# Will this change to a Trainium2 kernel pass its check?

The kernel runs 4 model parts in a row (lintf, samvit, mingru, tinystar) on the 8 cores of one Trainium2 chip. It is written with Tile and Bass and kept as a source tree under src/, which a build step joins into one file. The check builds it, runs it in the instruction-level simulator with the race detector on, and compares the outputs with a reference. The source before the change passes.

## The change

~~~diff
--- a/src/common/gelu.py
+++ b/src/common/gelu.py
@@ -1,19 +1,26 @@
 from src.common.isa import FN
 PER_BANK = 4
+def up(p, bank, tiles, rows, xT, w, units, ready):
+    deep = xT.shape[1]
+    for n, j in enumerate(tiles):
+        for k in range(deep):
+            lane = p.pe.after(ready, bank.free)
+            last = n == len(tiles) - 1 and k == deep - 1
+            m = (lane if last else lane.quiet).matmul(bank.ap[:, n * rows : (n + 1) * rows], w[:, k, units[j]], xT[:, k, :], start=k == 0, stop=k == deep - 1)
+    return m
+def gelu(p, hid, bank, tiles, cols, bias, m):
+    rows, marks = hid.shape[2], []
+    for n, j in enumerate(tiles):
+        marks.append(p.act.after(m).activation(hid[:, j, :], bank.ap[:, n * rows : (n + 1) * rows], FN.Gelu_apprx_tanh, bias=cols[:, bias + j : bias + j + 1]))
+    bank.free = marks[-1]
+    return marks
 def up_gelu(p, hid, xT, w, cols, bias, ring, ready, landed, per_bank=PER_BANK, units=None):
-    tiles, rows, deep = hid.shape[1], hid.shape[2], xT.shape[1]
+    tiles = hid.shape[1]
     units = units or [slice(j * 128, j * 128 + 128) for j in range(tiles)]
     marks = []
     for g in range(0, tiles, per_bank):
-        bank = p.bank[ring[(g // per_bank) % len(ring)]]
-        mine = range(g, min(g + per_bank, tiles))
-        for j in mine:
-            for k in range(deep):
-                lane = p.pe.after(ready, landed[g // per_bank], bank.free)
-                last = j == mine[-1] and k == deep - 1
-                m = (lane if last else lane.quiet).matmul(bank.ap[:, (j - g) * rows : (j - g + 1) * rows], w[:, k, units[j]], xT[:, k, :], start=k == 0, stop=k == deep - 1)
-        for j in mine:
-            marks.append(p.act.after(m).activation(hid[:, j, :], bank.ap[:, (j - g) * rows : (j - g + 1) * rows], FN.Gelu_apprx_tanh, bias=cols[:, bias + j : bias + j + 1]))
-        bank.free = marks[-1]
+        bank, mine = p.bank[ring[(g // per_bank) % len(ring)]], range(g, min(g + per_bank, tiles))
+        m = up(p, bank, mine, hid.shape[2], xT, w, units, [ready, landed[g // per_bank]])
+        marks += gelu(p, hid, bank, mine, cols, bias, m)
     return marks
 
--- a/src/lintf/mlp.py
+++ b/src/lintf/mlp.py
@@ -1,6 +1,6 @@
 from concourse import bass
 from src.common import exchange
-from src.common.gelu import up_gelu
+from src.common.gelu import gelu, up, up_gelu
 from src.common.isa import ALU, FN
 from src.common.mm import bias_row, chain
 from src.common.norm import centred, statistics
@@ -9,7 +9,7 @@
 from src.common.warm import pace, spin
 from src.lintf import config as C
 from src.lintf.mix import ALL, RESIDUAL
-PARTS = (4, 3)
+PARTS = (4, 1)
 def norm(p, x1, gap):
     t, cols, bank = p.t, p.t("l.cols"), p.bank[RESIDUAL]
     root = statistics(p, bank.ap, [ALL], t("stat"), t("mean"), t("root")[:, 0:1], C.EPS, x1)
@@ -29,13 +29,29 @@
         p.bank[b].free = m
         marks.append(m)
     return marks
-def product(p, slot, there):
-    t, part = p.t, p.bank[PARTS[slot]]
+def rows_of(p, slot):
+    return p.t("l.h2s")[:, slot, :].rearrange("p (k r) -> p k r", k=4)
+def product(p, there):
+    t, part = p.t, p.bank[PARTS[0]]
     landed = [p.stream.mark("l.up")] * 2
-    xT = t("l.h2s")[:, slot, :].rearrange("p (k r) -> p k r", k=4)
-    hid = up_gelu(p, t("l.hid")[:, slot, :, :], xT, t("l.up"), t("l.cols"), C.BIAS_UP, (0, 1), there, landed, units=hidden(8))
-    steps = [(t("l.hid")[:, slot, j, :], t("l.down")[:, j, :], hid[j], p.stream.mark(f"l.down{j // 4}")) for j in range(8)]
+    hid = up_gelu(p, t("l.hid"), rows_of(p, 0), t("l.up"), t("l.cols"), C.BIAS_UP, (0, 1), there, landed, units=hidden(8))
+    steps = [(t("l.hid")[:, j, :], t("l.down")[:, j, :], hid[j], p.stream.mark(f"l.down{j // 4}")) for j in range(8)]
     return chain(p, part.ap, steps, part.free)
+class Rest:
+    def __init__(self, p, there):
+        self.p, self.there, self.ups, self.hid = p, there, [], []
+    def up(self, half, bank):
+        p = self.p
+        tiles = range(4 * half, 4 * half + 4)
+        m = up(p, p.bank[bank], tiles, 128, rows_of(p, 1), p.t("l.up"), hidden(8), [self.there, p.stream.mark("l.up")])
+        self.ups.append((bank, tiles, m))
+    def gelu(self):
+        for bank, tiles, m in self.ups:
+            self.hid += gelu(self.p, self.p.t("l.rest"), self.p.bank[bank], tiles, self.p.t("l.cols"), C.BIAS_UP, m)
+    def down(self, half):
+        p, part = self.p, self.p.bank[PARTS[1]]
+        steps = [(p.t("l.rest")[:, j, :], p.t("l.down")[:, j, :], self.hid[j], p.stream.mark(f"l.down{half}")) for j in range(4 * half, 4 * half + 4)]
+        return chain(p, part.ap, steps, None if half else part.free, part="next" if half else "first")
 def stage(p, x1, gap, behind):
     t, bank = p.t, p.bank[RESIDUAL]
     spin(p, 2, 2)
@@ -47,14 +63,13 @@
     behind()
     spin(p, 2, 2)
     pace(p, 2, 3, t("l.xn"), h2)
-    return [product(p, slot, there[slot]) for slot in range(2)]
-def send(p, slot, side, part):
+    return product(p, there[0]), Rest(p, there[1])
+def share(p, slot, side, part):
     t, bank = p.t, p.bank[PARTS[slot]]
     own = 1 - side if slot == 0 else side
     residual = t("l.x1z")[:, bass.ds(own, 1), :].rearrange("p a n -> p (a n)")
     bank.free = p.dve.after(part, p.residual, p.empty).tensor_tensor(t("l.q")[:, slot, :], bank.ap, residual, ALU.add)
-    (sent,) = exchange.swap(p, (f"q{slot}", t("l.qfar")[:, slot, :], t("l.q")[:, slot, :], bank.free))
-    return sent, [sent.there, bank.free]
+    return f"q{slot}", t("l.qfar")[:, slot, :], t("l.q")[:, slot, :], bank.free
 def output(p, slot, ready):
     t, s = p.t, slice(slot, slot + 1)
     return p.dve.after(ready).tensor_tensor(t("l.y")[:, s, :], t("l.q")[:, s, :], t("l.qfar")[:, s, :], ALU.add)
--- a/src/lintf/plan.py
+++ b/src/lintf/plan.py
@@ -6,14 +6,17 @@
         ("l.wide_a", (2, 512), BF16),
         ("l.wide_m", (2, 512), BF16),
         ("l.bup", (128, 8), BF16),
-        ("l.cols", (128, 24), F32),
         ("l.rows", (5, 512), BF16),
     ]),
-    *pack("w1", 0, (A, M), [
+    *pack("const", 4480, (A, SAMVIT), [("l.cols", (128, 24), F32)]),
+    *pack("w1", 0, (A, A), [
         ("l.wk", (128, 4, 512), BF16),
         ("l.wv", (128, 4, 512), BF16),
         ("l.wq", (128, 4, 512), BF16),
         ("l.wo", (128, 4, 512), BF16),
+    ]),
+    *pack("w1", 14336, (M, SAMVIT), [("l.rest", (128, 8, 128), BF16)]),
+    *pack("w1", 16384, (A, SAMVIT), [
         ("l.up", (128, 4, 1024), BF16),
         ("l.down", (128, 8, 512), BF16),
     ]),
@@ -21,7 +24,7 @@
         ("l.q", (128, 2, 512), BF16),
         ("l.y", (128, 2, 512), BF16),
     ]),
-    *pack("w1", 36864, (A, M), [("l.x1z", (128, 2, 512), F32)]),
+    *pack("w4", 9216, (A, SAMVIT), [("l.x1z", (128, 2, 512), F32)]),
     *pack("act", 0, (A, M), [
         ("l.x", (128, 512), BF16),
         ("l.xn", (128, 512), BF16),
@@ -37,7 +40,7 @@
         ("l.mix", (128, 8, 64), BF16),
         ("l.mT", (128, 4, 128), BF16),
         ("l.h2T", (128, 4, 128), BF16),
-        ("l.hid", (128, 2, 8, 128), BF16),
+        ("l.hid", (128, 8, 128), BF16),
     ]),
 ]
 
--- a/src/mingru/mlp.py
+++ b/src/mingru/mlp.py
@@ -14,19 +14,20 @@
     t, bank = p.t, p.bank[RESIDUAL]
     steps = [(k, *step) for k in range(4) for step in ((t("m.y1")[:, tile(k)], t("m.order")), bias_col(p, t("m.rows"), 0, tile(k), C.ROWS))]
     return onto_tiles(p, rows_of(p, 0), steps, [y1, bank.free])
-def stage(p, trail):
+def stage(p, trail, other):
     t, rows, bank = p.t, C.ROWS, p.bank[RESIDUAL]
     x1, h2T = rows_of(p, 0), t("m.h2")[:, 0, :]
     steps = [(r, t("m.gT")[:, r, :]) for r in range(8)]
     m = turned_product(p, bank, t("m.wo"), steps, rows, 4, [trail.there, p.stream.mark("m.wo")], onto=True, pitch=C.BOTH)
     sq = p.act.after(m).activation(t("m.sq"), x1, FN.Square)
-    spin(p, 1, 2)
+    spin(p, 5, 2)
     gain = t("m.cols")[:, C.GAIN_M : C.GAIN_M + 4]
     h2 = rms_norm(p, h2T.rearrange("p (k r) -> p k r", k=4), x1, t("m.sq"), gain, (t("m.xg"), t("m.root")), C.EPS, p.bank[0], sq)
     p.act.engine.preload_act_table(FN.Silu)
     (far,) = exchange.swap(p, ("m_h2", t("m.h2")[:, 1, :], h2T, h2))
     p.stream.through("t.wq1", after=far.here)
-    spin(p, 1, 3)
+    send = other()
+    spin(p, 5, 3)
     hid, both = [], t("m.h2").rearrange("p s (k r) -> p s k r", k=4)
     for c, (gb, ub) in enumerate(RING):
         for b, w in ((gb, t("m.gate")), (ub, t("m.up"))):
@@ -40,12 +41,12 @@
     steps = [(j, t("m.hid")[:, j, :], hid[j // HALF], p.stream.mark("m.down")) for j in range(2 * HALF)]
     m = turned_product(p, bank, t("m.down"), steps, C.BOTH, 4, onto=True)
     share = p.dve.after(m).tensor_copy(t("m.pT"), rows_of(p, 1))
-    (swapped,) = exchange.swap(p, ("m_p", t("m.far"), t("m.pT").rearrange("p k r -> p (k r)"), share))
+    swapped, later = exchange.swap(p, ("m_p", t("m.far"), t("m.pT").rearrange("p k r -> p (k r)"), share), send)
     p.stream.through("t.down", after=swapped.here)
     other = t("m.far").rearrange("p (k r) -> p k r", k=4)
     parts = [p.dve.after(swapped.there, share).tensor_tensor(t("m.yT")[:, :, s], x1[:, :, s], other[:, :, s], ALU.add) for s in (slice(0, C.CRIT), slice(C.CRIT, rows))]
     bank.free = parts[1]
-    return parts[0]
+    return parts[0], [later.there, send[-1]]
 def output(p):
     t, bank = p.t, p.bank[1]
     m = rows_again(p, bank, t("m.yT"), p.bank[RESIDUAL].free)
--- a/src/mingru/plan.py
+++ b/src/mingru/plan.py
@@ -19,8 +19,8 @@
     *pack("w1", 0, ("m_scan", M), [
         ("m.gate", (128, 4, 768), BF16),
         ("m.up", (128, 4, 768), BF16),
-        ("m.down", (128, 6, 512), BF16),
     ]),
+    *pack("w2", 14336, ("m_scan", M), [("m.down", (128, 6, 512), BF16)]),
     *pack("act", 0, (A, T), [("m.y1", (64, 768), BF16)]),
     *pack("act", 2048, (A, M), [
         ("m.xq", (128, 4, 40), BF16),
--- a/src/samvit/attend.py
+++ b/src/samvit/attend.py
@@ -54,8 +54,6 @@
     v = p.dve.after(v).tensor_copy(t("s.v"), vb.ap[:, 0:384].rearrange("p (h f) -> p h f", h=6))
     vb.free = v
     return [q, k], v
-def stage(p, rows, gap):
-    hT = norm(p, rows)
-    gap()
-    return project(p, hT)
+def stage(p, rows):
+    return project(p, norm(p, rows))
 
--- a/src/samvit/mlp.py
+++ b/src/samvit/mlp.py
@@ -21,14 +21,14 @@
     t = p.t
     other = t("s.other").rearrange("p (k r) -> p k r", k=3)
     return [chain(p, out, [(other[:, k, :], t("s.far")[:, k, C.COLS[c]]) for k in range(3)], [heads.there, p.stream.mark("s.far")], part="next") for c, out in enumerate(halves(p, RESIDUAL))]
-def norm(p, x1):
+def norm(p, x1, rest):
     t, cols = p.t, p.t("s.cols")
     row = p.pairs[RESIDUAL][:, :, :].rearrange("p a f -> p (a f)")[:, 0:768]
     root, shift, negated = (t("root")[:, i : i + 1] for i in range(3))
     m = statistics(p, row, C.COLS, t("stat"), t("mean"), root, C.EPS, x1, negated)
     xn = centred_halves(p, t("s.xn"), p.pairs[RESIDUAL][:, :, :], t("mean"), root, negated, shift, m)
-    spin(p, 4, 2, after=p.steps[0])
-    spin(p, 4, 2, after=p.steps[1])
+    rest.up(0, 7)
+    spin(p, 4, 1, after=p.steps[1])
     turned = turn(p, t("s.xn"), (6, 0), (SIX[4:6], SIX[0:4]), xn)
     marks = []
     for lane, bank, m0, tiles in ((p.dve, 0, turned[1], range(0, 4)), (p.act, 6, turned[0], range(4, 6))):
@@ -37,19 +37,19 @@
                        C.column(cols, C.TILES_M, k, C.GAIN_M), C.column(cols, C.TILES_M, k, C.BIAS_M), m0)
         p.bank[bank].free = m
         marks.append(m)
-    spin(p, 4, 4, after=turned[1])
+    rest.up(1, 5)
     xh = p.act.after(xn).activation(t("s.xh"), row, FN.Copy, scale=0.5)
     p.act.engine.preload_act_table(FN.Gelu_apprx_tanh)
     p.bank[2 * RESIDUAL].free = p.bank[2 * RESIDUAL + 1].free = xh
     return marks, xh
-def stage(p, heads, gap):
+def stage(p, heads, rest):
     t = p.t
     p.stream.unpark("m.vec", "t.vec")
     x1 = projected(p, heads)
-    spin(p, 4, 3)
-    h2, xh = norm(p, x1)
-    gap()
+    spin(p, 4, 2)
+    h2, xh = norm(p, x1, rest)
     hid = up_gelu(p, t("s.hid"), t("s.h2T"), t("s.up"), t("s.cols"), C.BIAS_UP, (0, 1, 6, 7), h2, [p.stream.mark("s.up0", "s.up1", "s.up2")] * 3, units=hidden(12))
+    rest.gelu()
     roots(p)
     sent = []
     for c, out in enumerate(halves(p, PARTIAL)):
--- a/src/schedule.py
+++ b/src/schedule.py
@@ -53,21 +53,18 @@
             s_attend.empty(p)
             p.stream.unpark("s.vec", "s.rows")
             p.stream.through("l.down1", after=states.here)
-            parts = l_mlp.stage(p, l_mix.stage(p, k, states), lambda: s_attend.ahead(p), lambda: s_attend.prepare(p))
+            part, rest = l_mlp.stage(p, l_mix.stage(p, k, states), lambda: s_attend.ahead(p), lambda: s_attend.prepare(p))
             norm.roots(p)
-            rows, ready = l_mlp.send(p, 0, side, parts[0])
+            send = l_mlp.share(p, 0, side, part)
+            (rows,) = exchange.swap(p, send)
             p.stream.through("s.up2", after=rows.here)
-            late = lambda: rest.append(l_mlp.send(p, 1, side, parts[1])[1])
-            rest = []
-            qk, v = s_attend.stage(p, l_mlp.output(p, 0, ready), late)
+            qk, v = s_attend.stage(p, l_mlp.output(p, 0, [rows.there, send[-1]]))
             folds = m_windows.prepare(p)
             mT = s_scores.stage(p, qk, v)
             (heads,) = exchange.swap(p, ("heads", t("s.other"), t("s.mT").rearrange("p j r -> p (j r)"), mT))
             p.stream.through("t.kn1", after=heads.here)
             s_mlp.early(p, mT)
-            own = lambda rank: t("l.y")[:, 1 - rank // 4, :]
-            other_work = lambda: exchange.to_first(p, "y0", [(slots.by_rank(p.gathered["y0"]), own)], l_mlp.output(p, 1, rest))
-            halves, tails = s_mlp.stage(p, heads, other_work)
+            halves, tails = s_mlp.stage(p, heads, rest)
             p.stream.through("m.wo", after=halves.here)
             ready = m_windows.ahead(p)
             piece = m_windows.stage(p, folds, ready, halves.there)
@@ -77,22 +74,25 @@
             y1 = m_windows.rows(p, tails.there)
             t_query.ahead(p)
             p.dve.after(p.stream.mark("t.vec")).tensor_scalar(t("t.eighth"), t("t.rows")[0:2, :], 0.125, None, ALU.mult)
+            rest.down(0)
             t_keys.turn(p, range(0, 5), (4, 5, 6, 7))
-            warm.spin(p, 1, 2)
             g = m_scan.stage(p, pieces, ready)
             norm.roots(p)
             trail = exchange.scatter(p, "trail", t("m.gT"), t("m.g"), g)
             p.stream.through("m.down", after=trail.here)
             m_mlp.early(p, y1)
+            part = rest.down(1)
             t_keys.turn(p, range(5, 12), (3, 4, 5, 6))
-            warm.spin(p, 1, 1)
-            y2 = m_mlp.stage(p, trail)
+            y2, q1 = m_mlp.stage(p, trail, lambda: l_mlp.share(p, 1, side, part))
             t_query.prepare(p, pieces.here)
             q, k, hT = t_query.stage(p, y2)
             outs = [(slots.by_fours(p.gathered[name]), lambda rank, name=name: t("m." + name)) for name in ("y1", "y2")]
             mT = t_attend.stage(p, q, k, hT, lambda: exchange.to_first(p, "y1y2", outs, [y1, m_mlp.output(p)]))
             h2 = t_mlp.project(p, mT)
+            y0 = l_mlp.output(p, 1, q1)
             h2s = exchange.gather(p, "h2s", t("t.h2s"), t("t.h2T").rearrange("p k r -> p (k r)"), h2)
+            own = lambda rank: t("l.y")[:, 1 - rank // 4, :]
+            exchange.to_first(p, "y0", [(slots.by_rank(p.gathered["y0"]), own)], y0)
             for name in p.gathered:
                 p.foreign.append((h2s.here.sem, h2s.here.count, p.gathered[name]))
             t_mlp.rows(p)
@@ -101,10 +101,10 @@
             shares = exchange.scatter(p, "shares", t("t.shares"), t("t.part"), part, "R p (S c) -> S p R c")
             exchange.gather(p, "all", t("t.all"), t("t.y"), t_total.stage(p, shares))
         with tc.If(core == 0):
-            outputs.copy(p, p.outs[0], p.gathered["y0"], 8)
             outputs.copy(p, p.outs[1], p.gathered["y1"], 4)
             n = 8 * m_config.CRIT
             outputs.copy(p, p.outs[2][m_config.LENGTH - n :, :], p.gathered["y2"][:n, :], 3)
             outputs.copy(p, p.outs[2][: m_config.LENGTH - n, :], p.gathered["y2"][n:, :], 7)
+            outputs.copy(p, p.outs[0], p.gathered["y0"], 8)
         nc.scalar.dma_start(out=p.outs[3], in_=t("t.all").rearrange("p s c -> p (s c)"))
 
--- a/src/tinystar/plan.py
+++ b/src/tinystar/plan.py
@@ -14,10 +14,8 @@
         ("t.pick", (12, 96), F32),
         ("t.void", (1, 63), BF16),
     ]),
-    *pack("w4", 0, (FIRST, A), [
-        ("t.kn", (128, 12, 6, 64), BF16),
-        ("t.vn", (128, 12, 6, 64), BF16),
-    ]),
+    *pack("w4", 0, (FIRST, A), [("t.kn", (128, 12, 6, 64), BF16)]),
+    *pack("w4", 9216, ("m_mlp", A), [("t.vn", (128, 12, 6, 64), BF16)]),
     *pack("w4", 18432, ("s_mlp", A), [("t.kT", (128, 12, 3, 128), BF16)]),
     *pack("w1", 36864, ("m_scan", A), [
         ("t.wq", (128, 6, 768), BF16),
~~~

## Review

In which order do the stages of the schedule run?

~~~text
$ cat -n src/schedule.py | sed -n '1,80p'
1	from contextlib import ExitStack
2	from src.common import consts, exchange, norm, outputs, slots, warm
3	from src.common.isa import ALU, FN
4	from src.common.program import Program
5	from src.lintf import attend as l_attend
6	from src.lintf import loads as l_loads
7	from src.lintf import mix as l_mix
8	from src.lintf import mlp as l_mlp
9	from src.lintf import plan as l_plan
10	from src.mingru import config as m_config
11	from src.mingru import loads as m_loads
12	from src.mingru import mlp as m_mlp
13	from src.mingru import plan as m_plan
14	from src.mingru import scan as m_scan
15	from src.mingru import windows as m_windows
16	from src.samvit import attend as s_attend
17	from src.samvit import loads as s_loads
18	from src.samvit import mlp as s_mlp
19	from src.samvit import plan as s_plan
20	from src.samvit import scores as s_scores
21	from src.tinystar import attend as t_attend
22	from src.tinystar import keys as t_keys
23	from src.tinystar import loads as t_loads
24	from src.tinystar import mlp as t_mlp
25	from src.tinystar import plan as t_plan
26	from src.tinystar import query as t_query
27	from src.tinystar import total as t_total
28	PLAN = [*consts.PLAN, *slots.PLAN, *l_plan.PLAN, *s_plan.PLAN, *m_plan.PLAN, *t_plan.PLAN]
29	def fill(p, core):
30	    s_small, s_weights = s_loads.batches(p, core)
31	    m_small, gates, m_wo, m_mlp_weights = m_loads.batches(p)
32	    t_small, keys, values, t_first, t_late = t_loads.batches(p, core)
33	    for small in (s_small, m_small, t_small):
34	        p.stream.park(small)
35	    for batches in (s_weights, gates, keys, m_wo, m_mlp_weights, t_first, values, t_late):
36	        p.stream.add(batches)
37	def run(tc, ins, outs):
38	    with ExitStack() as stack, tc.manual_schedule():
39	        p = Program(tc, ins, outs, PLAN, stack)
40	        t, nc = p.t, p.nc
41	        p.stream.add(l_loads.batches(p))
42	        side = nc.vector.snap(nc.vector.partition_id() // 4)
43	        p.gathered = slots.gathered(p)
44	        with p.section("stack"):
45	            p.stream.through("l.rows2")
46	            core = nc.sync.partition_id()
47	            fill(p, core)
48	            norm.roots(p)
49	            consts.make(p)
50	            nc.gpsimd.remote_dma_hostgen_rebase()
51	            k, mine = l_attend.stage(p)
52	            states = exchange.gather(p, "states", t("l.states"), t("l.mine").rearrange("p j f -> p (j f)"), mine)
53	            s_attend.empty(p)
54	            p.stream.unpark("s.vec", "s.rows")
55	            p.stream.through("l.down1", after=states.here)
56	            parts = l_mlp.stage(p, l_mix.stage(p, k, states), lambda: s_attend.ahead(p), lambda: s_attend.prepare(p))
57	            norm.roots(p)
58	            rows, ready = l_mlp.send(p, 0, side, parts[0])
59	            p.stream.through("s.up2", after=rows.here)
60	            late = lambda: rest.append(l_mlp.send(p, 1, side, parts[1])[1])
61	            rest = []
62	            qk, v = s_attend.stage(p, l_mlp.output(p, 0, ready), late)
63	            folds = m_windows.prepare(p)
64	            mT = s_scores.stage(p, qk, v)
65	            (heads,) = exchange.swap(p, ("heads", t("s.other"), t("s.mT").rearrange("p j r -> p (j r)"), mT))
66	            p.stream.through("t.kn1", after=heads.here)
67	            s_mlp.early(p, mT)
68	            own = lambda rank: t("l.y")[:, 1 - rank // 4, :]
69	            other_work = lambda: exchange.to_first(p, "y0", [(slots.by_rank(p.gathered["y0"]), own)], l_mlp.output(p, 1, rest))
70	            halves, tails = s_mlp.stage(p, heads, other_work)
71	            p.stream.through("m.wo", after=halves.here)
72	            ready = m_windows.ahead(p)
73	            piece = m_windows.stage(p, folds, ready, halves.there)
74	            p.act.engine.preload_act_table(FN.Silu)
75	            pieces = exchange.gather(p, "pieces", t("m.pieces"), t("m.piece").rearrange("p k r -> p (k r)"), piece)
76	            p.stream.through("m.up", after=pieces.here)
77	            y1 = m_windows.rows(p, tails.there)
78	            t_query.ahead(p)
79	            p.dve.after(p.stream.mark("t.vec")).tensor_scalar(t("t.eighth"), t("t.rows")[0:2, :], 0.125, None, ALU.mult)
80	            t_keys.turn(p, range(0, 5), (4, 5, 6, 7))
~~~

Which samvit tiles lie in w1, w2, w4, const and act, and in which spans?

~~~text
$ cat -n src/samvit/plan.py | sed -n '1,46p'
1	from src.common.arena import pack
2	from src.common.isa import BF16, F32
3	FIRST, A, M = "l_attend", "s_attend", "s_mlp"
4	PLAN = [
5	    *pack("const", 7360, (FIRST, M), [
6	        ("s.wide", (4, 768), BF16),
7	        ("s.tall", (6, 128), BF16),
8	        ("s.cols", (128, 66), F32),
9	        ("s.bup", (128, 12), BF16),
10	        ("s.rows", (3, 768), BF16),
11	        ("s.half", (3, 768), BF16),
12	    ]),
13	    *pack("w2", 0, (FIRST, M), [
14	        ("s.wq", (128, 6, 384), BF16),
15	        ("s.wk", (128, 6, 384), BF16),
16	        ("s.wv", (128, 6, 384), BF16),
17	        ("s.own", (128, 3, 768), BF16),
18	        ("s.far", (128, 3, 768), BF16),
19	        ("s.up", (128, 6, 1536), BF16),
20	        ("s.down", (128, 12, 768), BF16),
21	    ]),
22	    *pack("w4", 18432, (FIRST, A), [("s.hank", (128, 6, 224), BF16)]),
23	    *pack("act", 0, (A, M), [
24	        ("s.xn", (128, 768), BF16),
25	        ("s.mT", (128, 3, 128), BF16),
26	    ]),
27	    *pack("act", 4096, (A, M), [
28	        ("s.hT", (128, 6, 128), BF16),
29	        ("s.qT", (128, 3, 128), BF16),
30	        ("s.kT", (128, 3, 128), BF16),
31	        ("s.v", (128, 6, 64), BF16),
32	        ("s.top", (128, 2, 3), F32),
33	        ("s.pr", (128, 2, 3, 128), BF16),
34	        ("s.prT", (128, 2, 3, 128), BF16),
35	    ]),
36	    *pack("act", 11392, (A, A), [
37	        ("s.shifted", (128, 2, 3, 128), F32),
38	        ("s.inverse", (128, 3, 128), F32),
39	    ]),
40	    *pack("act", 11392, (M, M), [
41	        ("s.xh", (128, 768), F32),
42	        ("s.h2T", (128, 6, 128), BF16),
43	        ("s.hid", (128, 12, 128), BF16),
44	        ("s.part", (128, 768), BF16),
45	    ]),
46	]
~~~

The diff moves m.down to w2 at 14336. Which mingru tiles lie around it and in w1, and in which spans?

~~~text
$ cat -n src/mingru/plan.py | sed -n '1,47p'
1	from src.common.arena import pack
2	from src.common.isa import BF16, F32
3	FIRST, A, G, M, T = "l_attend", "m_scan", "m_gates", "m_mlp", "t_attend"
4	PLAN = [
5	    *pack("const", 1024, ("s_attend", M), [
6	        ("m.tall", (6, 128), BF16),
7	        ("m.wide", (1, 512), BF16),
8	        ("m.rows", (1, 512), BF16),
9	        ("m.cols", (128, 15), F32),
10	        ("m.fold", (128, 64), BF16),
11	        ("m.order", (64, 40), BF16),
12	    ]),
13	    *pack("w3", 0, (FIRST, M), [
14	        ("m.wy", (128, 4, 128), BF16),
15	        ("m.wu", (128, 4, 128), BF16),
16	        ("m.wf", (128, 4, 128), BF16),
17	        ("m.wo", (128, 8, 512), BF16),
18	    ]),
19	    *pack("w1", 0, ("m_scan", M), [
20	        ("m.gate", (128, 4, 768), BF16),
21	        ("m.up", (128, 4, 768), BF16),
22	        ("m.down", (128, 6, 512), BF16),
23	    ]),
24	    *pack("act", 0, (A, T), [("m.y1", (64, 768), BF16)]),
25	    *pack("act", 2048, (A, M), [
26	        ("m.xq", (128, 4, 40), BF16),
27	        ("m.sq", (128, 4, 40), BF16),
28	        ("m.xg", (128, 4, 40), F32),
29	        ("m.root", (128, 40), F32),
30	        ("m.piece", (128, 4, 40), BF16),
31	    ]),
32	    *pack("act", 5120, (A, M), [
33	        ("m.th", (128, 320), F32),
34	        ("m.keep", (128, 320), F32),
35	        ("m.feed", (128, 320), F32),
36	        ("m.trail", (128, 320), F32),
37	        ("m.side", (128, 320), F32),
38	        ("m.g", (128, 8, 40), BF16),
39	    ]),
40	    *pack("act", 12288, (A, T), [
41	        ("m.sg", (128, 6, 80), F32),
42	        ("m.hid", (128, 6, 80), BF16),
43	        ("m.pT", (128, 4, 40), BF16),
44	        ("m.yT", (128, 4, 40), BF16),
45	        ("m.y2", (40, 512), BF16),
46	    ]),
47	]
~~~

The diff gives t.vn its own pack at w4 9216 from m_mlp on. Which tinystar tiles share w4, w1, w2 and const with the lintf tiles that now live longer?

~~~text
$ cat -n src/tinystar/plan.py | sed -n '1,62p'
1	from src.common.arena import pack
2	from src.common.isa import BF16, F32
3	FIRST, A, M, S = "l_attend", "t_attend", "t_mlp", "t_sum"
4	PLAN = [
5	    *pack("const", 4608, ("s_attend", S), [
6	        ("t.cols", (128, 40), F32),
7	        ("t.tall", (39, 128), BF16),
8	        ("t.sel", (12, 96), BF16),
9	        ("t.swap", (128, 128), BF16),
10	    ]),
11	    *pack("const", 15616, (FIRST, S), [
12	        ("t.rows", (4, 768), BF16),
13	        ("t.eighth", (2, 768), BF16),
14	        ("t.pick", (12, 96), F32),
15	        ("t.void", (1, 63), BF16),
16	    ]),
17	    *pack("w4", 0, (FIRST, A), [
18	        ("t.kn", (128, 12, 6, 64), BF16),
19	        ("t.vn", (128, 12, 6, 64), BF16),
20	    ]),
21	    *pack("w4", 18432, ("s_mlp", A), [("t.kT", (128, 12, 3, 128), BF16)]),
22	    *pack("w1", 36864, ("m_scan", A), [
23	        ("t.wq", (128, 6, 768), BF16),
24	        ("t.wk", (128, 6, 2, 64), BF16),
25	        ("t.wv", (128, 6, 64), BF16),
26	    ]),
27	    *pack("w2", 20480, ("m_scan", S), [
28	        ("t.wo", (128, 6, 768), BF16),
29	        ("t.up", (128, 6, 384), BF16),
30	        ("t.down", (128, 3, 768), BF16),
31	    ]),
32	    *pack("act", 2048, (A, S), [
33	        ("t.c", (128, 6, 12), F32),
34	        ("t.sq", (128, 6, 12), BF16),
35	        ("t.cg", (128, 6, 12), F32),
36	        ("t.root", (128, 12), F32),
37	        ("t.hT", (128, 6, 12), BF16),
38	        ("t.xb", (128, 6, 12), BF16),
39	        ("t.qT", (128, 6, 12), BF16),
40	        ("t.vnew", (12, 64), BF16),
41	        ("t.top", (128, 3), F32),
42	        ("t.tot", (128, 3), F32),
43	        ("t.inv", (128, 3), F32),
44	        ("t.mT", (128, 6, 12), BF16),
45	        ("t.h2T", (128, 6, 12), BF16),
46	    ]),
47	    *pack("act", 4096, (A, S), [
48	        ("t.qq", (128, 12, 32), BF16),
49	        ("t.mix", (128, 3, 64), BF16),
50	        ("t.x1", (12, 768), BF16),
51	        ("t.hid", (128, 3, 96), BF16),
52	        ("t.res", (128, 6, 12), F32),
53	    ]),
54	    *pack("w2", 0, (A, S), [
55	        ("t.pr", (128, 3, 2, 384), BF16),
56	        ("t.prT", (128, 3, 6, 128), BF16),
57	    ]),
58	    *pack("w2", 9216, (M, S), [
59	        ("t.part", (96, 768), BF16),
60	        ("t.y", (96, 96), BF16),
61	    ]),
62	]
~~~

The schedule's visible part ends at line 80. Where do the rest of the stages stand, and which loads does each through call release?

~~~text
$ cat -n src/schedule.py | sed -n '80,109p'
80	            t_keys.turn(p, range(0, 5), (4, 5, 6, 7))
81	            warm.spin(p, 1, 2)
82	            g = m_scan.stage(p, pieces, ready)
83	            norm.roots(p)
84	            trail = exchange.scatter(p, "trail", t("m.gT"), t("m.g"), g)
85	            p.stream.through("m.down", after=trail.here)
86	            m_mlp.early(p, y1)
87	            t_keys.turn(p, range(5, 12), (3, 4, 5, 6))
88	            warm.spin(p, 1, 1)
89	            y2 = m_mlp.stage(p, trail)
90	            t_query.prepare(p, pieces.here)
91	            q, k, hT = t_query.stage(p, y2)
92	            outs = [(slots.by_fours(p.gathered[name]), lambda rank, name=name: t("m." + name)) for name in ("y1", "y2")]
93	            mT = t_attend.stage(p, q, k, hT, lambda: exchange.to_first(p, "y1y2", outs, [y1, m_mlp.output(p)]))
94	            h2 = t_mlp.project(p, mT)
95	            h2s = exchange.gather(p, "h2s", t("t.h2s"), t("t.h2T").rearrange("p k r -> p (k r)"), h2)
96	            for name in p.gathered:
97	                p.foreign.append((h2s.here.sem, h2s.here.count, p.gathered[name]))
98	            t_mlp.rows(p)
99	            warm.spin(p, 6, 2)
100	            part = t_mlp.stage(p, h2s)
101	            shares = exchange.scatter(p, "shares", t("t.shares"), t("t.part"), part, "R p (S c) -> S p R c")
102	            exchange.gather(p, "all", t("t.all"), t("t.y"), t_total.stage(p, shares))
103	        with tc.If(core == 0):
104	            outputs.copy(p, p.outs[0], p.gathered["y0"], 8)
105	            outputs.copy(p, p.outs[1], p.gathered["y1"], 4)
106	            n = 8 * m_config.CRIT
107	            outputs.copy(p, p.outs[2][m_config.LENGTH - n :, :], p.gathered["y2"][:n, :], 3)
108	            outputs.copy(p, p.outs[2][: m_config.LENGTH - n, :], p.gathered["y2"][n:, :], 7)
109	        nc.scalar.dma_start(out=p.outs[3], in_=t("t.all").rearrange("p s c -> p (s c)"))
~~~

The schedule adds t_loads batches of keys and values into one ordered stream. Which batch writes t.vn, t.wq and t.down?

~~~text
$ cat -n src/tinystar/loads.py | sed -n '1,45p'
1	import numpy as np
2	from concourse import bass
3	from src.common.stream import Batch
4	from src.common.vectors import pieces, plain, tall_loads
5	from src.tinystar import config as C
6	def cache(p, core, name, tile):
7	    src = p.ins[f"tinystar_{name}_past"].rearrange("(m s j) o n e -> m s j (o n) e", m=3, s=8)
8	    batches = []
9	    for m in range(3):
10	        mine = src[m, bass.ds(core, 1), :, :, :].rearrange("s j n e -> (s j) n e")
11	        rows, loads = slice(4 * m, 4 * m + 4), []
12	        for part, first, deep in ((tile[0:64, rows, :, :], 0, 6), (tile[64:128, rows, 0:5, :], 384, 5)):
13	            keys = mine[:, first : first + 64 * deep, :].rearrange("j (p t) e -> p j t e", t=deep)
14	            loads.append((part, keys))
15	        batches.append(Batch(f"t.{name}n{m}", loads))
16	    return batches
17	def selection():
18	    out = np.zeros((8, 12, 96), np.float32)
19	    for r in range(8):
20	        for i in range(12):
21	            out[r, i, 32 * (i // 4) + 4 * r + i % 4] = 1
22	    return out
23	def batches(p, core):
24	    i, t = (lambda n: p.ins["tinystar_" + n]), p.t
25	    def deep(name, src, first, last, to=None):
26	        return Batch(f"t.{to or name}", pieces(t("t." + name), plain(i(src)), first, last, 2))
27	    row = lambda n: i(n).rearrange("(a n) -> a n", a=1)
28	    table = p.nc.inline_tensor(selection(), name="row_selection")
29	    small = [
30	        Batch("t.vec", tall_loads([i(n) for n in C.TALL], t("t.tall")) + [
31	            (t("t.rows")[0:1, :], row("b_o")),
32	            (t("t.rows")[1:2, :], row("b_down")),
33	            (t("t.rows")[2:3, 0:64], row("b_k")),
34	            (t("t.rows")[2:3, 64:128], row("b_k")),
35	            (t("t.rows")[3:4, 0:64], row("b_v")),
36	        ], "scalar"),
37	    ]
38	    keys = [
39	        Batch("t.pick", [(t("t.pick"), table[bass.ds(core, 1), :, :].rearrange("a i n -> (a i) n"))]),
40	        *cache(p, core, "k", t("t.kn")),
41	    ]
42	    values = cache(p, core, "v", t("t.vn"))
43	    new = [Batch("t.wk", [(t("t.wk")[:, :, 0, :], plain(i("w_k")))]), Batch("t.wv", [(t("t.wv"), plain(i("w_v")))])]
44	    return small, keys, values, [deep("wq", "w_q", 0, 4, "wq0"), deep("wq", "w_q", 4, 6, "wq1"), *new], [
45	        deep("wo", "w_o", 0, 6), deep("up", "w_up", 0, 6), Batch("t.down", [(t("t.down"), plain(i("w_down")))])]
~~~

The plan files show no overlap of l.rest (w1 14336 to 16384) or of m.down (w2 14336 to 20480) with tiles still to be read, if old readers are done. The diff places rest.up into banks 7 and 5 inside the samvit norm. Which banks do samvit norm, projected and the down products hold then, and what frees them?

~~~text
$ cat -n src/samvit/mlp.py | sed -n '1,61p'
1	from src.common import exchange
2	from src.common.gelu import up_gelu
3	from src.common.isa import ALU, FN
4	from src.common.mm import bias_row, chain
5	from src.common.norm import centred_halves, roots, statistics
6	from src.common.turn import bf16, scaled, turn
7	from src.common.vectors import SIX, hidden
8	from src.common.warm import spin
9	from src.samvit import config as C
10	RESIDUAL, PARTIAL = 1, 2
11	def halves(p, pair):
12	    return [p.pairs[pair][:, 0, :], p.pairs[pair][:, 1, 0:256]]
13	def early(p, mT):
14	    t, x = p.t, p.t("l.y")[:, 0, :]
15	    for c, out in enumerate(halves(p, RESIDUAL)):
16	        cols = C.COLS[c]
17	        steps = [(t("ident"), x[:, C.CHUNKS[c]]), bias_row(p, t("s.rows"), C.ROW_O, cols, 128)]
18	        steps += [(t("s.mT")[:, k, :], t("s.own")[:, k, cols], mT) for k in range(3)]
19	        chain(p, out, steps, [p.bank[2].free, p.bank[3].free, p.stream.mark("s.own")], part="first")
20	def projected(p, heads):
21	    t = p.t
22	    other = t("s.other").rearrange("p (k r) -> p k r", k=3)
23	    return [chain(p, out, [(other[:, k, :], t("s.far")[:, k, C.COLS[c]]) for k in range(3)], [heads.there, p.stream.mark("s.far")], part="next") for c, out in enumerate(halves(p, RESIDUAL))]
24	def norm(p, x1):
25	    t, cols = p.t, p.t("s.cols")
26	    row = p.pairs[RESIDUAL][:, :, :].rearrange("p a f -> p (a f)")[:, 0:768]
27	    root, shift, negated = (t("root")[:, i : i + 1] for i in range(3))
28	    m = statistics(p, row, C.COLS, t("stat"), t("mean"), root, C.EPS, x1, negated)
29	    xn = centred_halves(p, t("s.xn"), p.pairs[RESIDUAL][:, :, :], t("mean"), root, negated, shift, m)
30	    spin(p, 4, 2, after=p.steps[0])
31	    spin(p, 4, 2, after=p.steps[1])
32	    turned = turn(p, t("s.xn"), (6, 0), (SIX[4:6], SIX[0:4]), xn)
33	    marks = []
34	    for lane, bank, m0, tiles in ((p.dve, 0, turned[1], range(0, 4)), (p.act, 6, turned[0], range(4, 6))):
35	        for n, k in enumerate(tiles):
36	            m = scaled(p, lane, t("s.h2T")[:, k, :], bf16(p.bank[bank])[:, n * 128 : n * 128 + 128],
37	                       C.column(cols, C.TILES_M, k, C.GAIN_M), C.column(cols, C.TILES_M, k, C.BIAS_M), m0)
38	        p.bank[bank].free = m
39	        marks.append(m)
40	    spin(p, 4, 4, after=turned[1])
41	    xh = p.act.after(xn).activation(t("s.xh"), row, FN.Copy, scale=0.5)
42	    p.act.engine.preload_act_table(FN.Gelu_apprx_tanh)
43	    p.bank[2 * RESIDUAL].free = p.bank[2 * RESIDUAL + 1].free = xh
44	    return marks, xh
45	def stage(p, heads, gap):
46	    t = p.t
47	    p.stream.unpark("m.vec", "t.vec")
48	    x1 = projected(p, heads)
49	    spin(p, 4, 3)
50	    h2, xh = norm(p, x1)
51	    gap()
52	    hid = up_gelu(p, t("s.hid"), t("s.h2T"), t("s.up"), t("s.cols"), C.BIAS_UP, (0, 1, 6, 7), h2, [p.stream.mark("s.up0", "s.up1", "s.up2")] * 3, units=hidden(12))
53	    roots(p)
54	    sent = []
55	    for c, out in enumerate(halves(p, PARTIAL)):
56	        steps = [bias_row(p, t("s.half"), C.ROW_DOWN, C.COLS[c], 128)]
57	        steps += [(t("s.hid")[:, j, :], t("s.down")[:, j, C.COLS[c]], hid[j], p.stream.mark(f"s.down{j // 4}")) for j in range(12)]
58	        m = chain(p, out, steps, p.bank[4 + c].free)
59	        m = p.bank[4 + c].free = p.dve.after(m, xh).tensor_tensor(t("s.part")[:, C.COLS[c]], out, t("s.xh")[:, C.COLS[c]], ALU.add)
60	        sent.append(exchange.scatter(p, f"halves{c}", t(f"s.halves{c}"), t("s.part")[:, C.COLS[c]], m, "R (m S j) c -> S (R m j) c", m=4, j=4))
61	    return sent
~~~

Bank 1 becomes the place of the rest's sum from rest.down(0) until share in m_mlp.stage. Which banks do the mingru mlp stages use in that span?

~~~text
$ cat -n src/mingru/mlp.py | sed -n '1,53p'
1	from src.common import exchange
2	from src.common.isa import ALU, FN
3	from src.common.mm import bias_col, chain
4	from src.common.thin import onto_tiles, rms_norm, rows_again, tile, turned_product, view
5	from src.common.turn import bf16
6	from src.common.warm import spin
7	from src.mingru import config as C
8	RESIDUAL = 7
9	RING = ((1, 2), (3, 4))
10	HALF = 3
11	def rows_of(p, who):
12	    return view(p.bank[RESIDUAL], 4, C.BOTH)[:, :, who * C.ROWS : (who + 1) * C.ROWS]
13	def early(p, y1):
14	    t, bank = p.t, p.bank[RESIDUAL]
15	    steps = [(k, *step) for k in range(4) for step in ((t("m.y1")[:, tile(k)], t("m.order")), bias_col(p, t("m.rows"), 0, tile(k), C.ROWS))]
16	    return onto_tiles(p, rows_of(p, 0), steps, [y1, bank.free])
17	def stage(p, trail):
18	    t, rows, bank = p.t, C.ROWS, p.bank[RESIDUAL]
19	    x1, h2T = rows_of(p, 0), t("m.h2")[:, 0, :]
20	    steps = [(r, t("m.gT")[:, r, :]) for r in range(8)]
21	    m = turned_product(p, bank, t("m.wo"), steps, rows, 4, [trail.there, p.stream.mark("m.wo")], onto=True, pitch=C.BOTH)
22	    sq = p.act.after(m).activation(t("m.sq"), x1, FN.Square)
23	    spin(p, 1, 2)
24	    gain = t("m.cols")[:, C.GAIN_M : C.GAIN_M + 4]
25	    h2 = rms_norm(p, h2T.rearrange("p (k r) -> p k r", k=4), x1, t("m.sq"), gain, (t("m.xg"), t("m.root")), C.EPS, p.bank[0], sq)
26	    p.act.engine.preload_act_table(FN.Silu)
27	    (far,) = exchange.swap(p, ("m_h2", t("m.h2")[:, 1, :], h2T, h2))
28	    p.stream.through("t.wq1", after=far.here)
29	    spin(p, 1, 3)
30	    hid, both = [], t("m.h2").rearrange("p s (k r) -> p s k r", k=4)
31	    for c, (gb, ub) in enumerate(RING):
32	        for b, w in ((gb, t("m.gate")), (ub, t("m.up"))):
33	            for n in range(HALF):
34	                cols = slice(n * C.BOTH, (n + 1) * C.BOTH)
35	                m = chain(p, p.bank[b].ap[:, cols], [(w[:, k, tile(HALF * c + n)], both[:, :, k, :]) for k in range(4)], [h2, far.there, p.stream.mark("m.gate", "m.up"), p.bank[b].free])
36	            if b == gb:
37	                g = p.act.after(m).activation(t("m.sg")[:, HALF * c : HALF * c + HALF, :], view(p.bank[gb], HALF, C.BOTH), FN.Silu)
38	        hid.append(p.dve.after(m, g).tensor_tensor(t("m.hid")[:, HALF * c : HALF * c + HALF, :], view(p.bank[ub], HALF, C.BOTH), t("m.sg")[:, HALF * c : HALF * c + HALF, :], ALU.mult))
39	        p.bank[gb].free, p.bank[ub].free = g, hid[-1]
40	    steps = [(j, t("m.hid")[:, j, :], hid[j // HALF], p.stream.mark("m.down")) for j in range(2 * HALF)]
41	    m = turned_product(p, bank, t("m.down"), steps, C.BOTH, 4, onto=True)
42	    share = p.dve.after(m).tensor_copy(t("m.pT"), rows_of(p, 1))
43	    (swapped,) = exchange.swap(p, ("m_p", t("m.far"), t("m.pT").rearrange("p k r -> p (k r)"), share))
44	    p.stream.through("t.down", after=swapped.here)
45	    other = t("m.far").rearrange("p (k r) -> p k r", k=4)
46	    parts = [p.dve.after(swapped.there, share).tensor_tensor(t("m.yT")[:, :, s], x1[:, :, s], other[:, :, s], ALU.add) for s in (slice(0, C.CRIT), slice(C.CRIT, rows))]
47	    bank.free = parts[1]
48	    return parts[0]
49	def output(p):
50	    t, bank = p.t, p.bank[1]
51	    m = rows_again(p, bank, t("m.yT"), p.bank[RESIDUAL].free)
52	    bank.free = p.act.after(m).copy(t("m.y2"), bf16(bank, C.ROWS)[:, 0:512])
53	    return bank.free
~~~

Loads of t.vn come after those of m.down, t.wq and t.wk, released by m_p.here. rest.up fills banks 7 and 5 during the samvit norm. What do the scores leave in banks 5 and 7, and is each bank's free set?

~~~text
$ cat -n src/samvit/scores.py | sed -n '1,48p'
1	from src.common.isa import ALU, FN, X
2	from src.common.turn import bf16
3	from src.common.warm import spin
4	from src.samvit.attend import EVEN, ODD
5	MIX, SUMS = 7, 3
6	def scores(p, par, qk):
7	    t, lo, bank = p.t, par * 64, p.bank[(EVEN, ODD)[par]]
8	    for j in range(3):
9	        lane = p.pe.after(qk)
10	        m = (lane if j == 2 else lane.quiet).matmul(bank.ap[:, j * 128 : j * 128 + 128], t("s.qT")[lo : lo + 64, j, :], t("s.kT")[lo : lo + 64, j, :], start=False, stop=True, skip_group_check=True)
11	    return m
12	def weights(p, par, m):
13	    t, bank = p.t, p.bank[(EVEN, ODD)[par]]
14	    s = bank.ap[:, 0:384].rearrange("p (j r) -> p j r", j=3)
15	    top, shifted = t("s.top")[:, par, :], t("s.shifted")[:, par, :, :]
16	    m = p.dve.after(m).tensor_reduce(top, s, X, ALU.max)
17	    m = bank.free = p.dve.after(m).tensor_tensor(shifted, s, top.rearrange("p (j a) -> p j a", a=1).to_broadcast([128, 3, 128]), ALU.subtract)
18	    return p.act.after(m).activation(t("s.pr")[:, par, :, :], shifted, FN.Exp)
19	def turned(p, par, m):
20	    t, bank = p.t, p.bank[par]
21	    dst = bf16(bank)[:, 0:384].rearrange("p (j r) -> p j r", j=3)
22	    for j in range(3):
23	        lane = p.pe.after(m, bank.free)
24	        k = (lane if j == 2 else lane.quiet).transpose(dst[:, j, :], t("s.pr")[:, par, j, :], t("ident"))
25	    bank.free = p.dve.after(k).tensor_copy(t("s.prT")[:, par, :, :], dst) if par == 0 else p.act.after(k).copy(t("s.prT")[:, par, :, :], dst)
26	    return bank.free
27	def stage(p, qk, v):
28	    t = p.t
29	    raw = [scores(p, par, qk) for par in range(2)]
30	    spin(p, 4, 3)
31	    raised = [weights(p, par, raw[par]) for par in range(2)]
32	    ready = [turned(p, par, raised[par]) for par in range(2)]
33	    spin(p, 4, 1)
34	    ones, marks = t("ones").to_broadcast([128, 64]), []
35	    for name in (SUMS, MIX):
36	        out = p.bank[name].ap[:, 0:384].rearrange("p (j r) -> p j r", j=3)
37	        for par in range(2):
38	            for j in range(3):
39	                lane = p.pe.after(ready[par], v, p.bank[name].free)
40	                a = ones if name == SUMS else t("s.v")[:, 2 * j + par, :]
41	                last = par == 1 and j == 2
42	                m = (lane if last else lane.quiet).matmul(out[par * 64 : par * 64 + 64, j, :], a, t("s.prT")[:, par, j, :], start=True, stop=True)
43	        marks.append(m)
44	    inverse, view = t("s.inverse"), lambda b: p.bank[b].ap[:, 0:384].rearrange("p (j r) -> p j r", j=3)
45	    m = p.bank[SUMS].free = p.act.after(marks[0]).activation(inverse, view(SUMS), FN.Ln)
46	    m = p.act.after(m).activation(inverse, inverse, FN.Exp, scale=-1.0)
47	    p.bank[MIX].free = p.dve.after(marks[1], m).tensor_tensor(t("s.mT"), view(MIX), inverse, ALU.mult)
48	    return p.bank[MIX].free
~~~

mlp.py line 25 passes bank 0 to rms_norm. Does rms_norm in src/common/thin.py set the bank's free mark after its last read?

~~~text
$ cat -n src/common/thin.py | sed -n '1,60p'
1	from src.common.isa import ALU
2	from src.common.mm import chain
3	from src.common.norm import root_of
4	from src.common.turn import bf16
5	def tile(k):
6	    return slice(128 * k, 128 * k + 128)
7	def view(bank, tiles, rows):
8	    return bank.ap[:, 0 : tiles * rows].rearrange("p (k r) -> p k r", k=tiles)
9	def turned_product(p, bank, w, steps, rows, tiles, ready=None, onto=False, pitch=None):
10	    pitch = pitch or rows
11	    for i, (k, x, *marks) in enumerate(steps):
12	        for j in range(tiles):
13	            last = i == len(steps) - 1 and j == tiles - 1
14	            lane = p.pe.after(ready, marks, None if onto else bank.free)
15	            m = (lane if last else lane.quiet).matmul(
16	                bank.ap[:, j * pitch : j * pitch + rows], w[:, k, tile(j)], x,
17	                start=i == 0 and j == 0 and not onto, stop=last, skip_group_check=True)
18	    return m
19	def onto_tiles(p, out, steps, ready):
20	    for i, (k, a, b) in enumerate(steps):
21	        lane = p.pe.after(ready)
22	        m = (lane if i == len(steps) - 1 else lane.quiet).matmul(out[:, k, :], a, b, start=i == 0, stop=True, skip_group_check=True)
23	    return m
24	def sums(p, bank, parts, ready):
25	    ones = p.t("ones").to_broadcast([128, 128])
26	    return chain(p, bank.ap[:, 0 : parts[0].shape[-1]], [(ones, x) for x in parts], [ready, bank.free])
27	def over_tiles(x, tiles):
28	    rows = x.shape[-1]
29	    return x.rearrange("p (a r) -> p a r", a=1).to_broadcast([128, tiles, rows])
30	def over_rows(columns, rows):
31	    tiles = columns.shape[-1]
32	    return columns.rearrange("p (k a) -> p k a", a=1).to_broadcast([128, tiles, rows])
33	def rms_norm(p, out, x, sq, gain, room, eps, bank, ready):
34	    scaled, root = room
35	    tiles, rows = x.shape[1], x.shape[2]
36	    m = sums(p, bank, [sq[:, k, :] for k in range(tiles)], ready)
37	    g = p.dve.after(ready).tensor_tensor(scaled, x, over_rows(gain, rows), ALU.mult)
38	    m = bank.free = root_of(p, root, bank.ap[:, 0:rows], 1.0 / (128 * tiles), eps, m)
39	    return p.dve.after(g, m).tensor_tensor(out, scaled, over_tiles(root, tiles), ALU.mult)
40	def layer_norm(p, out, x, xb, order, gain, bias, room, eps, bank, ready, x_ready=None):
41	    centred, sq, scaled, root = room
42	    tiles, rows, n = x.shape[1], x.shape[2], 128 * len(order)
43	    m = sums(p, bank, [xb[:, k, :] for k in order], ready)
44	    mean = over_tiles(bank.ap[:, 0:rows], tiles)
45	    c = p.dve.after(m, ready, x_ready).scalar_tensor_tensor(centred, mean, -1.0 / n, x, ALU.mult, ALU.add)
46	    bank.free = c
47	    m = p.dve.after(c).tensor_tensor(sq, centred, centred, ALU.mult)
48	    m = sums(p, bank, [sq[:, k, :] for k in order], m)
49	    parts = [(0, tiles)] + ([(tiles, len(order))] if len(order) > tiles else [])
50	    for a, b in parts:
51	        g = p.dve.after(c).tensor_tensor(scaled[:, a:b, :], centred[:, 0 : b - a, :], over_rows(gain[:, a:b], rows), ALU.mult)
52	    m = bank.free = root_of(p, root, bank.ap[:, 0:rows], 1.0 / n, eps, m)
53	    m = p.dve.after(g, m).tensor_tensor(scaled, scaled, over_tiles(root, len(order)), ALU.mult)
54	    return p.dve.after(m).tensor_tensor(out, scaled, over_rows(bias, rows), ALU.add)
55	def rows_again(p, bank, src, ready):
56	    dst, tiles = bf16(bank, src.shape[-1]), src.shape[1]
57	    for k in range(tiles):
58	        lane = p.pe.after(ready, bank.free)
59	        m = (lane if k == tiles - 1 else lane.quiet).transpose(dst[:, tile(k)], src[:, k, :], p.t("ident"))
60	    return m
~~~

windows.py is the stage between the samvit down products and rest.down(0). What do m_windows.rows and ahead read from, which banks do they use, and what frees bank 1?

~~~text
$ cat -n src/mingru/windows.py | sed -n '1,32p'
1	from src.common.isa import ALU
2	from src.common.mm import chain
3	from src.common.thin import rms_norm, view
4	from src.common.vectors import FOUR, columns
5	from src.mingru import config as C
6	N = C.OWN
7	def prepare(p):
8	    t, ident = p.t, p.t("ident")
9	    p.pool.after(p.empty).tensor_tensor(t("m.fold"), ident[:, 0:64], ident[:, 64:128], ALU.add)
10	    p.pool.tensor_copy(t("m.order")[:, 0 : C.CRIT], ident[:N, C.REST : C.ROWS])
11	    return p.pool.tensor_copy(t("m.order")[:, C.CRIT : C.ROWS], ident[:N, 0 : C.REST])
12	def ahead(p):
13	    t, cols = p.t, p.t("m.cols")
14	    m = columns(p, cols[:, 0 : C.SHIFTED], [(t("m.tall"), [slice(0, 128)]), (t("m.wide"), FOUR)], 2, p.stream.mark("m.vec"), p.act)
15	    return p.pool.after(m).tensor_scalar(cols[:, C.SHIFTED : C.SHIFTED + 1], cols[:, C.BIAS_F : C.BIAS_F + 1], C.SHIFT, 0.5, ALU.add, ALU.mult)
16	def stage(p, folds, ready, halves):
17	    t, bank = p.t, p.bank[0]
18	    out = view(bank, 4, C.ROWS)
19	    for k, s in enumerate(FOUR):
20	        lane = p.pe.after(folds, halves, bank.free)
21	        m = (lane if k == 3 else lane.quiet).matmul(out[:, k, :], t("s.halves0")[:, s], t("m.fold")[:, 0 : C.ROWS], start=True, stop=True)
22	    bank.free = x = p.dve.after(m).tensor_copy(t("m.xq"), out)
23	    sq = p.dve.after(x).tensor_tensor(t("m.sq"), t("m.xq"), t("m.xq"), ALU.mult)
24	    gain = t("m.cols")[:, C.GAIN_A : C.GAIN_A + 8 : 2]
25	    return rms_norm(p, t("m.piece"), t("m.xq"), t("m.sq"), gain, (t("m.xg"), t("m.root")), C.EPS, p.bank[1], [sq, ready])
26	def rows(p, tails):
27	    t, fold, low, high = p.t, p.t("m.fold"), p.bank[2], p.bank[3]
28	    a = chain(p, low.ap[:N, :], [(fold, t("s.halves0"))], low.free)
29	    b = chain(p, high.ap[:N, 0:256], [(fold, t("s.halves1"))], [tails, high.free])
30	    low.free = p.dve.after(a).tensor_copy(t("m.y1")[:, 0:512], low.ap[:N, :])
31	    high.free = p.act.after(b).copy(t("m.y1")[:, 512:768], high.ap[:N, 0:256])
32	    return [low.free, high.free]
~~~

windows.py line 25 gives bank 1 to rms_norm, and thin.py line 38 sets that bank's free after its last read, so rest.down(0) waits. scores.py lines 17 and 47 free banks 5 and 7. The body of keys.turn, of root_of and tinystar/attend.py were not read and stay open. Does the changed kernel pass?

## Verdict

1. The change defers the second lintf half: up in the samvit norm, down around the scan, q1 with m_p, y0 after h2s.
2. Memory, w1: l.rest (w1 14336 to 16384) lies above m.up, which ends at 2 x 6144 = 12288, and below l.up at 16384.
3. Memory, w4: l.x1z (w4 9216 to 13312) meets t.vn only; its load follows m_p.here (mingru/mlp.py 44), and the m_p share follows the q1 read on DVE.
4. Memory, w2: m.down (w2 14336 to 20480) ends where t.wo begins; its load waits for trail.here, after s.own and s.far were used.
5. Memory, const: l.cols (const 4480 to 4576) ends before t.cols at 4608.
6. Banks 5 and 7: scores.py 17 and 47 free them; up_gelu's three groups use 0, 1, 6; rest.gelu frees 5 and 7 before the partial products.
7. Bank 1 is freed by rms_norm (windows.py 25, thin.py 38) before rest.down(0). It then holds the sum; spins moved to 5, rms_norm in the mingru mlp uses 0, and share frees 1 before the gate chain waits on it.
8. Open, weighed small: keys.turn's body and tinystar/attend.py. Likely passes.

Forecast: passes.

## The check

~~~text
tile_stack_lintf_samvit_mingru_tinystar.py: 46 modules, 1737 lines
Relative error of output 0 in the simulator: 3.418e-03
Relative error of output 1 in the simulator: 4.462e-03
Relative error of output 2 in the simulator: 5.450e-03
Relative error of output 3 in the simulator: 6.437e-03
1 passed
~~~

## What the pass rests on

The check passed with all four outputs below 0.7 percent relative error, so the prediction held. Bank 1 now carries the lintf sum up to the first gate product, the closest reuse found. Does the kernel still pass if share no longer hands its mark to bank 1, with slot 0 left as it was?

In src/lintf/mlp.py, share reads the down sum of slot 1 out of bank 1 on DVE and leaves its mark in bank.free. The first gate product in src/mingru/mlp.py writes bank 1 on PE after waiting for that mark. Its other waits are h2, which DVE raises before share, the peer's far.there, and weight loads; none follows the q1 read. Without the mark PE may overwrite the bank while DVE still has to read it, so the race detector should stop the run.

~~~diff
--- a/src/lintf/mlp.py
+++ b/src/lintf/mlp.py
@@ -68,8 +68,9 @@
     t, bank = p.t, p.bank[PARTS[slot]]
     own = 1 - side if slot == 0 else side
     residual = t("l.x1z")[:, bass.ds(own, 1), :].rearrange("p a n -> p (a n)")
-    bank.free = p.dve.after(part, p.residual, p.empty).tensor_tensor(t("l.q")[:, slot, :], bank.ap, residual, ALU.add)
-    return f"q{slot}", t("l.qfar")[:, slot, :], t("l.q")[:, slot, :], bank.free
+    m = p.dve.after(part, p.residual, p.empty).tensor_tensor(t("l.q")[:, slot, :], bank.ap, residual, ALU.add)
+    bank.free = m if slot == 0 else bank.free
+    return f"q{slot}", t("l.qfar")[:, slot, :], t("l.q")[:, slot, :], m
 def output(p, slot, ready):
     t, s = p.t, slice(slot, slot + 1)
     return p.dve.after(ready).tensor_tensor(t("l.y")[:, s, :], t("l.q")[:, s, :], t("l.qfar")[:, s, :], ALU.add)
~~~

A PSUM bank conflict is likely on bank 1, between the DVE tensor_tensor of share in src/lintf/mlp.py and the PE gate matmul reached from src/mingru/mlp.py line 36.

~~~text
tile_stack_lintf_samvit_mingru_tinystar.py: 46 modules, 1738 lines
E   concourse.bass_interp.WorkerRaceCondition: Worker process crashed during simulation: 1 (exit code 1), 2 (exit code 1), 3 (exit code 1), 4 (exit code 1), 5 (exit code 1), 8 (exit code 1)
E   Worker 1 raised bass_rust.PsumBankConflict: PSUM bank conflict (core 0): PE WRITE(pair0) and the earlier DVE READ(pair0) both use PSUM bank 1, partitions 0-31, and nothing orders them: the earlier instruction is DVE instruction #75 and engine PE is only synchronized with DVE instructions through #74. Two engines may not access one 2048-byte PSUM bank within the same 32-partition quadrant at the same time, reads included and whether or not their bytes overlap (here partitions 0-127 on DVE and 0-127 on PE): the bank is one single-ported RAM per partition and the hardware does not arbitrate. On trn2 the NEFF runs to completion and NRT reports TRAINIUM_NC_ERROR_TYPE_PSUM_COLLISION (NRT_EXEC_COMPLETED_WITH_ERR, code 1004), a colliding read can return corrupted data and a colliding Activation or DVE write is mostly dropped; measured for every pairing of a PE write, an Activation read or write and a DVE read or write in one block, clean across quadrants and across banks. Order the two with a semaphore wait, or put them on different banks. (neuron-cc's scheduler fences such pairs, in a p
E   Prior Instruction I-3167 : DVE TensorTensor out=[dt.bfloat16@timed_kernel/l.q_1194_set+512:[[1024, 128], [1, 512]]] in=[dt.float32@pair0_set+512:[[1024, 128], [1, 512]], dt.float32@timed_kernel/l.x1z_278_set:R[DVE_tmp_6297][[1024, 128], [1, 512]]] op=AluOpType.add  update:S[lane_dve]++1 layer=timed_kernel
E   Current Instruction I-3175 :  PE Matmult wait:S[load6]>=48 out=[dt.float32@pair0_set+512:[[1024, 128], [1, 80]]] in=[dt.bfloat16@timed_kernel/m.h2_2718_set:[[320, 128], [160, 2], [1, 40]], dt.bfloat16@timed_kernel/m.gate_147_set:[[3072, 128], [1, 128]]] start_tensor_calc=True stop_tensor_calc=False tile_size=(128, 128) tile_position=(0, 0)  layer=timed_kernel
E   Prior READ AP: PhysicalAccessPattern(ap=[[1024, 128], [1, 512]], offset=512, dtype=dt.float32, dynamic_ap_info=None, memref='pair0', memsetref='pair0_set', shape_register=None, bass_ap=None)
E   Current WRITE AP: PhysicalAccessPattern(ap=[[1024, 128], [1, 80]], offset=512, dtype=dt.float32, dynamic_ap_info=None, memref='pair0', memsetref='pair0_set', shape_register=None, bass_ap=None)
E   Prior Instruction Traceback:
E     File "test_sim_stack_lintf_samvit_mingru_tinystar.py", line 1161, in test_tile_stack_lintf_samvit_mingru_tinystar
E       _rtest()
E     File "test_sim_stack_lintf_samvit_mingru_tinystar.py", line 867, in test_tile_stack_lintf_samvit_mingru_tinystar
E       _ret = tile_stack_lintf_samvit_mingru_tinystar_kernel(tc, ins, outs)
E     File "src/main.py:18, in tile_stack_lintf_samvit_mingru_tinystar_kernel
E       schedule__run(tc, ins, outs)
E     File "src/schedule.py:86, in schedule__run
E       y2, q1 = mingru_mlp__stage(p, trail, lambda: lintf_mlp__share(p, 1, side, part))
E     File "src/mingru/mlp.py:29, in mingru_mlp__stage
E       send = other()
E     File "src/schedule.py:86, in <lambda>
E       y2, q1 = mingru_mlp__stage(p, trail, lambda: lintf_mlp__share(p, 1, side, part))
E     File "src/lintf/mlp.py:71, in lintf_mlp__share
E       m = p.dve.after(part, p.residual, p.empty).tensor_tensor(t("l.q")[:, slot, :], bank.ap, residual, common_isa__ALU.add)
E     File "src/common/lanes.py:38, in <lambda>
E       return lambda *args, **how: self.issue(op, True, args, how)
E     File "src/common/lanes.py:30, in issue
E       inst = getattr(self.engine, op)(*args, **how)
E   Current Instruction Traceback:
E     File "test_sim_stack_lintf_samvit_mingru_tinystar.py", line 1161, in test_tile_stack_lintf_samvit_mingru_tinystar
E       _rtest()
E     File "test_sim_stack_lintf_samvit_mingru_tinystar.py", line 867, in test_tile_stack_lintf_samvit_mingru_tinystar
E       _ret = tile_stack_lintf_samvit_mingru_tinystar_kernel(tc, ins, outs)
E     File "src/main.py:18, in tile_stack_lintf_samvit_mingru_tinystar_kernel
E       schedule__run(tc, ins, outs)
E     File "src/schedule.py:86, in schedule__run
E       y2, q1 = mingru_mlp__stage(p, trail, lambda: lintf_mlp__share(p, 1, side, part))
E     File "src/mingru/mlp.py:36, in mingru_mlp__stage
E       m = common_mm__chain(p, p.bank[b].ap[:, cols], [(w[:, k, common_thin__tile(mingru_mlp__HALF * c + n)], both[:, :, k, :]) for k in range(4)], [h2, far.there, p.stream.mark("m.gate", "m.up"), p.bank[b].free])
E     File "src/common/mm.py:5, in common_mm__chain
E       m = (lane if last else lane.quiet).matmul(out, a, b, start=part != "next" and i == 0, stop=last, skip_group_check=part is not None)
E     File "src/common/lanes.py:9, in <lambda>
E       return lambda *args, **how: self.lane.issue(op, False, args, how)
E     File "src/common/lanes.py:30, in issue
E       inst = getattr(self.engine, op)(*args, **how)
E   (The other workers' errors are in this exception's `raised`, and on stderr.)
1 failed
~~~

## Why

The changed kernel passed. One part of what keeps it safe is the handover of PSUM bank 1: share in src/lintf/mlp.py reads the slot 1 down sum there on DVE and leaves its mark in bank.free, and the gate chain in src/mingru/mlp.py waits for that mark on PE. With that mark alone withheld, the run failed: PE was synchronized with DVE only through #74, while the read was #75. The runs do not isolate the new places of l.x1z, l.rest and m.down, or the later q1 and y0 sends.

The second forecast named the right two instructions; worker 1 raised PsumBankConflict.

In these runs, the handover of bank 1 from the DVE read of the down sum to the PE gate write held with the read's mark in bank.free and failed without it.

Read before the verdict: src/schedule.py:1-80, src/samvit/plan.py:1-46, src/mingru/plan.py:1-47, src/tinystar/plan.py:1-62, src/schedule.py:80-109, src/tinystar/loads.py:1-45, src/samvit/mlp.py:1-61, src/mingru/mlp.py:1-53, src/samvit/scores.py:1-48, src/common/thin.py:1-60, src/mingru/windows.py:1-32.
